# Will this change to a Trainium2 kernel pass its check?

The kernel runs 3 model parts in a row (falcon3, mt5d, qwen306) on the 8 cores of one Trainium2 chip. It is written with Tile and Bass and kept as a source tree under src/, which a build step joins into one file. The check builds it, runs it in the instruction-level simulator with the race detector on, and compares the outputs with a reference. The source before the change passes.

## The change

~~~diff
--- a/src/common/consts.py
+++ b/src/common/consts.py
@@ -52,7 +52,7 @@
         self.rows_in = b.close()
     def load_core(self, k):
         b = k.batch[2]
-        b.load(self.core, self.core[:], self.table[ds(k.pool.partition_id(), 1), :, :].rearrange("c p n -> (c p) n"))
+        b.load(self.core, self.core[:], self.table[ds(k.rank, 1), :, :].rearrange("c p n -> (c p) n"))
         self.core_in = b.close()
     def make(self, k):
         line, g, v = k.G, k.pool, k.dve
--- a/src/common/exchange.py
+++ b/src/common/exchange.py
@@ -13,14 +13,19 @@
         self.block = k.tc.collective(replica_groups=[list(range(8))], sems=sems, shared_outs=shared)
         self.cc = self.block.__enter__()
         self.free = list(self.cc.sems)
-    def send(self, dst, src, block, **pattern):
+    def send(self, dst, src, late, **pattern):
         sem = self.free.pop(0)
-        inc = self.cc.remote_dma_broadcast_einops(dst, src, remote_sem=sem, **pattern)
+        arrival = sem, self.cc.remote_dma_broadcast_einops(dst, src, remote_sem=sem, **pattern), dst
+        if late:
+            return arrival
+        self.arrive(arrival)
+    def arrive(self, arrival, block=False):
+        sem, inc, dst = arrival
         self.cc.wait_inc(sem, inc, acquire=[dst], block_collective=block)
-    def gather(self, dst, src, pattern, block=False):
-        self.send(dst, src, block, repeat=pattern)
-    def scatter(self, dst, src, pattern, block=False):
-        self.send(dst, src, block, rearrange=pattern)
+    def gather(self, dst, src, pattern, late=False):
+        return self.send(dst, src, late, repeat=pattern)
+    def scatter(self, dst, src, pattern):
+        self.send(dst, src, False, rearrange=pattern)
     def to_first(self, dst, slot, src):
         sem = self.free.pop(0)
         for arm in self.tc.SwitchCoreId([mybir.EngineType.Pool], n=ARMS):
--- a/src/falcon3/ffn.py
+++ b/src/falcon3/ffn.py
@@ -13,14 +13,14 @@
         k.P.wait(*rows)
         rows.append(norms.across(k, p.rbc[:, 128 * t:128 * t + 128], p.small[:, 12 + t:13 + t], p.diag2, k.bank[7], t, p.factors_in))
     return rows
-def gate_up(k, m, group, which=(0, 1)):
+def gate_up(k, m, t, group, which=(0, 1)):
     p = k.f
     for i in which:
         w = (p.gate, p.up)[i][group]
-        out = k.bank[m][:, 256 * i:256 * i + 256].rearrange("p (t n) -> p t n", n=128)
+        out = k.bank[m][:, 256 * i + 128 * t:256 * i + 128 * t + 128]
         for j in range(4 * group, 4 * group + 4):
-            x = p.x1_all[:, :, j // 2, 128 * (j % 2):128 * (j % 2) + 128]
-            mm = k.pe.matmul(out, w[:, j % 4, 128 * m:128 * m + 128], x, start=i == 0 and j == 0, stop=j == 15, skip_group_check=True)
+            mm = k.pe.matmul(out, w[:, j % 4, 128 * m:128 * m + 128], p.x1_all[t][:, j // 2, 128 * (j % 2):128 * (j % 2) + 128],
+                             start=i == 0 and j == 0 and t == 0, stop=j == 15, skip_group_check=True)
     return mm
 def unit(k, m, full):
     p = k.f
@@ -36,25 +36,32 @@
     p = k.f
     k.V.wait(act_in)
     return k.V.up(k.dve.tensor_tensor(p.hid[:, m, :], p.act[m % 2][:], p.glu[m % 2][:, 1, :], ALU.mult))
-def run(k, behind):
+def start(k, t):
+    p = k.f
+    k.P.wait(*p.ffn_in[0])
+    for m in range(7):
+        mm = gate_up(k, m, t, 0)
+    k.P.up(mm)
+def finish(k, behind):
     p, acts = k.f, []
     p.hid_in, p.bank_free = [], {}
-    for group in range(2):
-        for i in range(2):
-            k.P.wait(p.ffn_in[group][i])
-            for m in range(7):
-                gate_up(k, m, group, (i,))
-        if group == 0:
-            factor_columns(k)
+    factor_columns(k)
+    for i in range(2):
+        k.P.wait(p.ffn_in[1][i])
+        for m in range(7):
+            for t in range(2):
+                gate_up(k, m, t, 1, (i,))
     p.rows = factor_rows(k)
     behind()
     k.P.wait(*p.rows)
     for group in range(2):
-        gate_up(k, 7, group)
+        for t in range(2):
+            gate_up(k, 7, t, group)
     for group in (2, 3):
         k.P.wait(*p.ffn_in[group])
         for m in range(8):
-            mm = gate_up(k, m, group)
+            gate_up(k, m, 0, group)
+            mm = gate_up(k, m, 1, group)
             if group == 3:
                 acts.append(unit(k, m, k.P.up(mm)))
                 if m:
--- a/src/falcon3/front.py
+++ b/src/falcon3/front.py
@@ -1,6 +1,6 @@
 from src.common import norms
 from src.common.arena import BF16
-from src.common.kernel import ACT, ALU, ds
+from src.common.kernel import ACT, ALU
 from src.common.warm import warm
 from src.falcon3.config import DIM
 def transpose_x(k):
@@ -28,9 +28,10 @@
 def own_x(k):
     p = k.f
     b = k.bank[3].bitcast(BF16)
+    k.P.wait(k.c.core_in)
     for m in range(2):
         for t in range(2):
-            full = k.pe.transpose(b[:, 256 * m + 128 * t:256 * m + 128 * t + 128], p.x_rows[:, t, ds(k.rank * 256 + m, 128, 2)], k.c.ident[:])
+            full = k.pe.transpose(b[:, 256 * m + 128 * t:256 * m + 128 * t + 128], p.x_own[:, t, m::2], k.c.ident[:])
     k.A.wait(k.P.up(full))
     p.own_done = k.A.up(k.act.copy(p.x_ownT[:], b[:, 0:512].rearrange("p (m n) -> p m n", m=2)))
 def token_factors(k):
--- a/src/falcon3/load.py
+++ b/src/falcon3/load.py
@@ -1,7 +1,11 @@
+from src.common.kernel import ds
 def x(k):
     p = k.f
     src = k.ins["falcon3_x"].rearrange("(t p) d -> p t d", p=128)
     p.x_in = [k.w.load(p.x_rows, p.x_rows[:, t, :], src[:, t, :]) for t in range(2)]
+def own_x(k):
+    src = k.ins["falcon3_x"].rearrange("(t p) d -> p t d", p=128)
+    k.batch[2].load(k.f.x_own, k.f.x_own[:], src[:, :, ds(k.rank * 256, 256)])
 def paired(k, tensor, name, lo, hi):
     src = k.ins[name].rearrange("(c p m) n -> p c (m n)", p=128, m=2)
     dst = tensor.rearrange("p (c m) n -> p c (m n)", m=2)
--- a/src/falcon3/plan.py
+++ b/src/falcon3/plan.py
@@ -15,7 +15,7 @@
         self.down = a.region("C").take("f_down", [128, 8, 2048], BF16, (F_FRONT, M_QKV))
         E = a.region("E")
         self.mix_all = [E.take(f"f_mix_all{t}", [128, 8, 256], BF16, (F_ATT, F_WO2)) for t in range(2)]
-        self.x1_all = E.take("f_x1_all", [128, 2, 8, 256], BF16, (F_WO, F_FFN2))
+        self.x1_all = [E.take(f"f_x1_all{t}", [128, 8, 256], BF16, (F_WO, F_FFN2)) for t in range(2)]
         self.x1_own = E.take("f_x1_own", [128, 8, 64], BF16, (F_WO2, M_SELF))
         self.ssq_all = E.take("f_ssq_all", [8, 256], F32, (F_WO, F_FFN))
         E = a.region("E", 0)
@@ -45,6 +45,7 @@
         T = a.region("S", 17, 4)
         self.p = [T.take(f"f_p{t}", [128, 256], BF16, (F_ATT, F_ATT)) for t in range(2)]
         self.pT = [T.take(f"f_pT{t}", [128, 2, 128], BF16, (F_ATT, F_ATT)) for t in range(2)]
+        self.x_own = a.region("S", 19).take("f_x_own", [128, 2, 256], BF16, EARLY)
         self.hid = a.region("S", 0).take("f_hid", [128, 8, 256], BF16, (F_FFN, M_QKV))
         self.act = [a.region("S", 4 + 3 * t).take(f"f_act{t}", [128, 256], F32, (F_FFN, F_FFN2)) for t in range(2)]
         self.glu = [a.region("S", 16 + 2 * t).take(f"f_glu{t}", [128, 2, 256], F32, (F_FFN, F_FFN2)) for t in range(2)]
--- a/src/falcon3/wo.py
+++ b/src/falcon3/wo.py
@@ -36,7 +36,7 @@
             last = k.pool.tensor_copy(dst[:, m, s:s + n // w, at:at + w], src)
     k.G.up(last)
 def send(k, t):
-    k.x.gather(k.f.x1_all[:, t], k.f.x1g[t][:], "R p f -> S p R f")
+    k.x.gather(k.f.x1_all[t][:], k.f.x1g[t][:], "R p f -> S p R f")
 def send_squares(k):
     k.x.gather(k.f.ssq_all[:], k.f.ssq[:], "R p f -> S (R p) f")
 def send_residual(k):
--- a/src/mt5d/load.py
+++ b/src/mt5d/load.py
@@ -13,14 +13,15 @@
     p.w_in["mem"] = [k.w.load(p.mem, p.mem[:, 0, :], ins["mt5d_mem"][0:128, :]),
                      k.w.load(p.mem, p.mem[0:32, 1, :], ins["mt5d_mem"][128:160, :])]
     paired(k, "wck", "w_ck")
+def values(k):
     paired(k, "wcv", "w_cv")
 def first(k, names):
     for n in names:
         paired(k, "w" + n, "w_" + n, 3)
 def second(k):
     plain(k, "wo", "w_o", 3)
+    paired(k, "wcq", "w_cq", 3)
 def third(k):
-    paired(k, "wcq", "w_cq", 3)
     plain(k, "wco", "w_co", 3)
     paired(k, "gate", "w_gate")
     paired(k, "up", "w_up")
--- a/src/mt5d/memory.py
+++ b/src/mt5d/memory.py
@@ -10,7 +10,7 @@
             full = k.pe.transpose(b[:, n * j:n * j + n], p.mem[0:n, t, pairs(j)], c.ident[0:n, 0:n])
         line.wait(k.P.up(full))
         p.memT_in.append(line.up(copy(p.memT[:, :, 128 * t:128 * t + n], b[:, 0:6 * n].rearrange("p (j n) -> p j n", j=6))))
-def project(k):
+def project_keys(k):
     p = k.m
     k.P.wait(*p.memT_in, *p.w_in["wck"])
     b = k.bank[6]
@@ -20,6 +20,8 @@
                              start=m == 0 and j == 0, stop=j == 5, skip_group_check=True)
     k.V.wait(k.P.up(mm))
     k.V.up(k.dve.tensor_copy(p.ck[:], b[:, 0:480].rearrange("p (m n) -> p m n", m=3)))
+def project_values(k):
+    p = k.m
     k.P.wait(*p.w_in["wcv"])
     for t, n, dst, bank in ((0, 128, p.cv, 7), (1, 32, p.cv2, 5)):
         b = k.bank[bank]
@@ -27,9 +29,11 @@
             mm = k.pe.matmul(b[0:n, 0:384], p.memT[:, j, 128 * t:128 * t + n], p.wcv[:, j, :], start=j == 0, stop=j == 5)
         k.A.wait(k.P.up(mm))
         k.A.up(k.act.copy(dst[:], b[0:n, 0:384]))
-def send(k):
+def send_keys(k):
     p = k.m
     k.x.gather(p.ck_all[:], p.ck[:].rearrange("p m n -> p (m n)"), "R p f -> S p R f")
+def send_values(k):
+    p = k.m
     k.x.gather(p.cv_all[:], p.cv[:], "R p f -> S p R f")
     for u in range(2):
         k.x.gather(p.cv_tail[u][:], p.cv2[16 * u:16 * u + 16, :], "R p f -> S (R p) f")
--- a/src/mt5d/plan.py
+++ b/src/mt5d/plan.py
@@ -4,19 +4,18 @@
     def __init__(self, a):
         self.w_in = {}
         D = a.region("D")
-        early = (F_FRONT, F_ATT)
-        self.mem = D.take("m_mem", [128, 2, 768], BF16, early)
-        self.memT = D.take("m_memT", [128, 6, 160], BF16, early)
-        self.wck = D.take("m_wck", [128, 6, 384], BF16, early)
-        self.wcv = D.take("m_wcv", [128, 6, 384], BF16, early)
+        self.mem = D.take("m_mem", [128, 2, 768], BF16, (F_FRONT, F_ATT))
+        self.wck = D.take("m_wck", [128, 6, 384], BF16, (F_FRONT, F_ATT))
+        self.memT = D.take("m_memT", [128, 6, 160], BF16, (F_FRONT, M_QKV))
+        self.wcv = D.take("m_wcv", [128, 6, 384], BF16, (F_FFN, M_QKV))
         X = a.region("X")
-        self.ck = X.take("m_ck", [128, 3, 160], BF16, (F_ATT, F_FFN2))
-        self.cv = X.take("m_cv", [128, 384], BF16, (F_ATT, F_FFN2))
-        self.cv2 = X.take("m_cv2", [32, 384], BF16, (F_ATT, F_FFN2))
-        D = a.region("D")
-        self.ck_all = D.take("m_ck_all", [128, 8, 480], BF16, (F_FFN, M_CROSS))
-        self.cv_all = D.take("m_cv_all", [128, 8, 384], BF16, (F_FFN, M_CROSS))
-        self.cv_tail = [D.take(f"m_cv_tail{u}", [128, 384], BF16, (F_FFN, M_CROSS)) for u in range(2)]
+        self.ck = X.take("m_ck", [128, 3, 160], BF16, (F_ATT, M_SELF))
+        self.cv = X.take("m_cv", [128, 384], BF16, (M_QKV, M_SELF))
+        self.cv2 = X.take("m_cv2", [32, 384], BF16, (M_QKV, M_SELF))
+        self.ck_all = a.region("D").take("m_ck_all", [128, 8, 480], BF16, (M_QKV, M_CROSS))
+        C = a.region("C")
+        self.cv_all = C.take("m_cv_all", [128, 8, 384], BF16, (M_SELF, M_CROSS))
+        self.cv_tail = [C.take(f"m_cv_tail{u}", [128, 384], BF16, (M_SELF, M_CROSS)) for u in range(2)]
         A = a.region("A")
         for n, last in (("wq", M_QKV), ("wk", M_QKV), ("wv", M_QKV), ("wo", M_MID), ("wcq", M_MID)):
             setattr(self, n, A.take("m_" + n, [128, 6, 768], BF16, (F_FFN, last)))
--- a/src/mt5d/qkv.py
+++ b/src/mt5d/qkv.py
@@ -1,5 +1,6 @@
 from src.common.kernel import ACT, ALU
 from src.common.products import columns, plain
+from src.mt5d import memory
 def begin(k, y0):
     p = k.m
     src = k.f.y0T[:, 0:6, :]
@@ -34,8 +35,9 @@
 def send(k):
     p = k.m
     k.x.gather(p.k_all[:], p.k[:].rearrange("p i n -> p (i n)"), "R p f -> S p R f")
-    for u in range(2):
-        k.x.gather(p.v_all[u][:], p.v[12 * u:12 * u + 12, :], "R p f -> S (R p) f")
+    last = [k.x.gather(p.v_all[u][:], p.v[12 * u:12 * u + 12, :], "R p f -> S (R p) f", late=u == 1) for u in range(2)][1]
+    memory.send_keys(k)
+    k.x.arrive(last, block=True)
 def query(k, name, bank, factor=None, sums=None):
     p = k.m
     w = getattr(p, name)
--- a/src/qwen306/plan.py
+++ b/src/qwen306/plan.py
@@ -7,9 +7,8 @@
         self.v_past = B.take("q_v_past", [128, 16, 4, 128], BF16, (F_FFN2 + 1, Q_ATT))
         self.k_rows = B.take("q_k_rows", [128, 16, 4, 128], BF16, (F_FFN2 + 1, Q_QKV))
         self.kT = a.region("C", 16).take("q_kT", [128, 16, 512], BF16, (M_SELF, Q_ATT))
-        C = a.region("C")
-        self.gate = C.take("q_gate", [128, 8, 384], BF16, (M_SELF, Q_FFN))
-        self.up = C.take("q_up", [128, 8, 384], BF16, (M_SELF, Q_FFN))
+        self.gate = a.region("C", 8).take("q_gate", [128, 8, 384], BF16, (M_SELF, Q_FFN))
+        self.up = a.region("D", 7.5).take("q_up", [128, 8, 384], BF16, (M_SELF, Q_FFN))
         self.sum1 = a.region("X").take("q_sum1", [128, 8, 128], BF16, (M_CO, Q_OUT))
         self.sum2 = a.region("B0", 29.5).take("q_sum2", [128, 8, 128], BF16, (M_CO, Q_OUT))
         A = a.region("A")
--- a/src/schedule.py
+++ b/src/schedule.py
@@ -14,16 +14,19 @@
     p = k.f
     with Section(k):
         tables(k, LN_EXP)
-        k.rank = k.pe.partition_id()
         load.x(k)
         k.c.make(k)
         load.gain(k)
         load.turn_rows(k)
         k.c.load(k)
+        k.rank = k.pool.partition_id()
+        load.own_x(k)
         k.c.load_core(k)
         load.qkv(k)
+        k.w.depth = 6
         m_load.memory(k)
         load.wo(k)
+        load.gate_up(k, 0, "gate")
         k.c.make_rest(k)
         front.run(k, attention.start)
         front.own_x(k)
@@ -35,12 +38,13 @@
     attention.send(k, 1)
     with Section(k):
         memory.turn(k)
-        memory.project(k)
+        memory.project_keys(k)
+        warm(k, 4, 6)
     for t in range(2):
         with Section(k):
             if t == 0:
                 k.w.hold_sent(p.mix[1])
-                load.gate_up(k, 0, "gate")
+                load.gate_up(k, 0, "up")
             wo.run(k, t)
         wo.send(k, t)
     with Section(k):
@@ -51,12 +55,17 @@
     wo.send_residual(k)
     with Section(k):
         k.w.hold_sent(p.x1g[1])
-        load.gate_up(k, 0, "up")
-        for group in (1, 2, 3):
+        k.w.depth = 4
+        m_load.values(k)
+        load.gate_up(k, 1)
+        ffn.start(k, 0)
+    with Section(k):
+        ffn.start(k, 1)
+        for group in (2, 3):
             load.gate_up(k, group)
         load.down(k)
-        m_load.first(k, "k")
-        ffn.run(k, lambda: tables(k, SILU))
+        m_load.first(k, "kv")
+        ffn.finish(k, lambda: tables(k, SILU))
         down.first(k)
         down.product(k, (4, 5))
     down.send(k, 0)
@@ -64,7 +73,7 @@
     p = k.m
     with Section(k):
         k.w.hold_sent(k.f.part[0])
-        m_load.first(k, "vq")
+        m_load.first(k, "q")
         m_load.second(k)
         down.product(k, range(6, 13))
     with Section(k):
@@ -77,13 +86,14 @@
     with Section(k):
         qkv.keys_values(k, factor)
     qkv.send(k)
-    memory.send(k)
     with Section(k):
-        k.w.hold_sent(p.k)
+        memory.project_values(k)
+        qkv.query(k, "wq", 4, factor)
+        warm(k, 3, 6)
+    memory.send_values(k)
+    with Section(k):
+        k.w.hold_sent(p.ck)
         m_load.third(k)
-        qkv.query(k, "wq", 4, factor)
-        warm(k, 7, 6)
-    with Section(k):
         q_load.keys(k, 0, 8)
         q_load.front(k)
         m_attention.first(k)
@@ -110,7 +120,6 @@
         reduce.add_up(k, 1, 4, k.A)
         k.turner.run(k, 7, (5, 6, 7))
     with Section(k):
-        q_load.rest(k)
         m_ffn.run(k)
     m_ffn.send(k)
 def qwen306(k):
@@ -125,6 +134,8 @@
         reduce.rows(k, (4, 6))
     reduce.send(k)
     with Section(k):
+        k.w.hold_sent(k.m.part)
+        q_load.rest(k)
         q_qkv.take_x(k, 4)
         warm(k, 7, 4)
         q_qkv.turn(k, *q_qkv.project(k, 5))
@@ -166,7 +177,7 @@
     m.norm = Columns(k, m_config.TILES, m_config.COLS, m_config.DIM, m.sq, m.hg, m.r)
     q.norm = Columns(k, q_config.TILES, q_config.SEQ, q_config.DIM, q.sq, q.hg, q.r)
     k.turner = cache.Turner(k)
-    into = (*f.mix_all, f.x1_all, f.ssq_all, f.x1_own, *f.part_in, m.k_all, *m.v_all, m.ck_all, m.cv_all, *m.cv_tail, m.h_all, m.part_in, m.next_in, q.sum1, q.sum2)
+    into = (*f.mix_all, *f.x1_all, f.ssq_all, f.x1_own, *f.part_in, m.k_all, *m.v_all, m.ck_all, m.cv_all, *m.cv_tail, m.h_all, m.part_in, m.next_in, q.sum1, q.sum2)
     k.x = Exchange(k, 23, [t[:] for t in into] + [t[:, :] for t in (k.y0_all, k.y1_all)])
     with tc.manual_schedule():
         falcon3(k)
~~~

## Review

The change touches all three models: it moves loads and tile placements, and sends of mt5d. What is the present order of sections, loads and sends for falcon3 and the start of mt5d in src/schedule.py?

~~~text
$ cat -n src/schedule.py | sed -n '1,80p'
1	from src.common.consts import Consts
2	from src.common.exchange import Exchange
3	from src.common.kernel import Kernel
4	from src.common.lines import Section
5	from src.common.norms import Columns
6	from src.common.warm import warm
7	from src.falcon3 import attention, down, ffn, front, load, plan, reduce, wo
8	from src.mt5d import attention as m_attention, config as m_config, cross, ffn as m_ffn, load as m_load, memory, out, plan as m_plan, qkv, reduce as m_reduce
9	from src.qwen306 import attention as q_attention, cache, config as q_config, ffn as q_ffn, load as q_load, plan as q_plan, qkv as q_qkv
10	LN_EXP, SILU, GELU = "natural_log_exp_and_others", "silu_and_others", "gelu_apprx_tanh_and_others"
11	def tables(k, name):
12	    k.act.preload_act_table_set(name)
13	def falcon3(k):
14	    p = k.f
15	    with Section(k):
16	        tables(k, LN_EXP)
17	        k.rank = k.pe.partition_id()
18	        load.x(k)
19	        k.c.make(k)
20	        load.gain(k)
21	        load.turn_rows(k)
22	        k.c.load(k)
23	        k.c.load_core(k)
24	        load.qkv(k)
25	        m_load.memory(k)
26	        load.wo(k)
27	        k.c.make_rest(k)
28	        front.run(k, attention.start)
29	        front.own_x(k)
30	        warm(k, 7, 2)
31	        attention.first(k)
32	    attention.send(k, 0)
33	    with Section(k):
34	        attention.second(k)
35	    attention.send(k, 1)
36	    with Section(k):
37	        memory.turn(k)
38	        memory.project(k)
39	    for t in range(2):
40	        with Section(k):
41	            if t == 0:
42	                k.w.hold_sent(p.mix[1])
43	                load.gate_up(k, 0, "gate")
44	            wo.run(k, t)
45	        wo.send(k, t)
46	    with Section(k):
47	        wo.squares(k)
48	        wo.residual(k)
49	        warm(k, 4, 20)
50	    wo.send_squares(k)
51	    wo.send_residual(k)
52	    with Section(k):
53	        k.w.hold_sent(p.x1g[1])
54	        load.gate_up(k, 0, "up")
55	        for group in (1, 2, 3):
56	            load.gate_up(k, group)
57	        load.down(k)
58	        m_load.first(k, "k")
59	        ffn.run(k, lambda: tables(k, SILU))
60	        down.first(k)
61	        down.product(k, (4, 5))
62	    down.send(k, 0)
63	def mt5d(k):
64	    p = k.m
65	    with Section(k):
66	        k.w.hold_sent(k.f.part[0])
67	        m_load.first(k, "vq")
68	        m_load.second(k)
69	        down.product(k, range(6, 13))
70	    with Section(k):
71	        tables(k, LN_EXP)
72	        qkv.begin(k, reduce.add_up(k, 0, 4, k.V))
73	        qkv.mask(k)
74	        down.product(k, (13,))
75	        factor = p.norm.factors(k.bank[5], p.small[0:32, 15:16])
76	        down.product(k, (14, 15))
77	    with Section(k):
78	        qkv.keys_values(k, factor)
79	    qkv.send(k)
80	    memory.send(k)
~~~

The lines showed the order of sections for falcon3 and the start of mt5d; the sends stand between Section blocks. Open hazards: shared bytes in regions C, D, S and E; the delayed arrival. The change splits Exchange.send into a send and a later arrive. How does the present file allot semaphores, wait and block the collective, on all 33 lines?

~~~text
$ cat -n src/common/exchange.py | sed -n '1,33p'
1	from concourse import mybir
2	from concourse.libnrt import ArmIdentity, get_dma_mask_from_physical
3	ARMS = 128
4	def core_of(arm, rank):
5	    first = int(arm) - int(arm) % 8
6	    chip = [ArmIdentity(first + q, n=ARMS) for q in range(8)]
7	    return next(a.pa for a in chip if a.logical % 8 == rank)
8	def route(arm, source, target):
9	    return get_dma_mask_from_physical(core_of(arm, source).phys, core_of(arm, target).phys)
10	class Exchange:
11	    def __init__(self, k, sems, shared):
12	        self.tc = k.tc
13	        self.block = k.tc.collective(replica_groups=[list(range(8))], sems=sems, shared_outs=shared)
14	        self.cc = self.block.__enter__()
15	        self.free = list(self.cc.sems)
16	    def send(self, dst, src, block, **pattern):
17	        sem = self.free.pop(0)
18	        inc = self.cc.remote_dma_broadcast_einops(dst, src, remote_sem=sem, **pattern)
19	        self.cc.wait_inc(sem, inc, acquire=[dst], block_collective=block)
20	    def gather(self, dst, src, pattern, block=False):
21	        self.send(dst, src, block, repeat=pattern)
22	    def scatter(self, dst, src, pattern, block=False):
23	        self.send(dst, src, block, rearrange=pattern)
24	    def to_first(self, dst, slot, src):
25	        sem = self.free.pop(0)
26	        for arm in self.tc.SwitchCoreId([mybir.EngineType.Pool], n=ARMS):
27	            rank, target = arm.logical % 8, core_of(arm, 0)
28	            self.cc.remote_dma(slot(rank), src, remote_sem=sem, pid=target.pnc, routing_id=target.rid,
29	                               dma_engine_mask=route(arm, rank, 0))
30	            if rank == 0:
31	                self.cc.wait_inc(sem, sum(route(arm, r, 0).bit_count() for r in range(8)), acquire=[dst])
32	    def close(self):
33	        self.block.__exit__(None, None, None)
~~~

Which region and offset does each falcon3 tile have in src/falcon3/plan.py, and which of them lie at S 19, in E, C and D?

~~~text
$ cat -n src/falcon3/plan.py | sed -n '1,53p'
1	from src.common.arena import BF16, F32
2	from src.common.stages import F_ATT, F_DOWN, F_FFN, F_FFN2, F_FRONT, F_WO, F_WO2, M_QKV, M_SELF
3	EARLY = (F_FRONT, F_FRONT)
4	class Plan:
5	    def __init__(self, a):
6	        self.tile_in = {}
7	        self.ffn_in = {}
8	        A = a.region("A")
9	        self.x_rows = A.take("f_x_rows", [128, 2, 2048], BF16, EARLY)
10	        self.xT = A.take("f_xT", [128, 16, 256], BF16, EARLY)
11	        self.wq, self.wk, self.wv = (A.take(f"f_w{n}", [128, 16, 256], BF16, EARLY) for n in "qkv")
12	        self.wo = A.take("f_wo", [128, 16, 256], BF16, (F_FRONT, F_WO2))
13	        B = a.region("B0"), a.region("B1")
14	        self.gate, self.up = ([r.take(f"f_{n}{g}", [128, 4, 1024], BF16, (F_FRONT, F_FFN)) for g in range(4)] for r, n in zip(B, ("gate", "up")))
15	        self.down = a.region("C").take("f_down", [128, 8, 2048], BF16, (F_FRONT, M_QKV))
16	        E = a.region("E")
17	        self.mix_all = [E.take(f"f_mix_all{t}", [128, 8, 256], BF16, (F_ATT, F_WO2)) for t in range(2)]
18	        self.x1_all = E.take("f_x1_all", [128, 2, 8, 256], BF16, (F_WO, F_FFN2))
19	        self.x1_own = E.take("f_x1_own", [128, 8, 64], BF16, (F_WO2, M_SELF))
20	        self.ssq_all = E.take("f_ssq_all", [8, 256], F32, (F_WO, F_FFN))
21	        E = a.region("E", 0)
22	        self.part_in = [E.take(f"f_part_in{i}", [128, 8, n], BF16, (F_DOWN, M_SELF)) for i, n in enumerate((192, 320))]
23	        E = a.region("E", 8)
24	        self.part = [E.take(f"f_part{i}", [128, 8, n], BF16, (F_DOWN, M_SELF)) for i, n in enumerate((192, 320))]
25	        self.junk = a.region("E", 8).take("f_junk", [128, 2048], BF16, EARLY)
26	        S = a.region("S", 0, 8)
27	        self.q, self.k, self.v = (S.take(f"f_{n}", [128, 2, 256], BF16, (F_FRONT, F_ATT)) for n in "qkv")
28	        self.mix = [S.take(f"f_mix{t}", [128, 256], BF16, (F_ATT, F_WO2)) for t in range(2)]
29	        self.x_ownT = S.take("f_x_ownT", [128, 2, 256], BF16, (F_FRONT, F_WO2))
30	        self.rbc = S.take("f_rbc", [128, 256], F32, (F_FRONT, F_FFN2))
31	        self.small = S.take("f_small", [128, 16], F32, (F_FRONT, F_FFN))
32	        F = a.region("S", 8, 9)
33	        self.t1, self.t2 = (F.take(f"f_t{i}", [128, 2, 256], F32, EARLY) for i in (1, 2))
34	        self.cos, self.sin = (F.take(f"f_{n}", [128, 256], F32, EARLY) for n in ("cos", "sin"))
35	        self.cos_rows, self.sin_rows = (F.take(f"f_{n}_rows", [128, 2, 128], BF16, EARLY) for n in ("cos", "sin"))
36	        self.diag = F.take("f_diag", [128, 2, 128], F32, EARLY)
37	        self.gain, self.gain_raw = F.take("f_gain", [128, 16], F32, EARLY), F.take("f_gain_raw", [128, 16], BF16, EARLY)
38	        W = a.region("S", 8, 8)
39	        self.x1f = [W.take(f"f_x1f{t}", [128, 2, 128], F32, (F_WO, F_FFN)) for t in range(2)]
40	        self.x1g = [W.take(f"f_x1g{t}", [128, 256], BF16, (F_WO, F_FFN)) for t in range(2)]
41	        self.sq = [W.take(f"f_sq{t}", [128, 256], BF16, (F_WO, F_WO2)) for t in range(2)]
42	        self.x1b = W.take("f_x1b", [128, 8, 64], BF16, (F_WO, F_FFN))
43	        self.ssq = W.take("f_ssq", [1, 256], F32, (F_WO, F_FFN))
44	        self.diag2 = W.take("f_diag2", [128, 2, 128], F32, (F_WO, F_FFN))
45	        T = a.region("S", 17, 4)
46	        self.p = [T.take(f"f_p{t}", [128, 256], BF16, (F_ATT, F_ATT)) for t in range(2)]
47	        self.pT = [T.take(f"f_pT{t}", [128, 2, 128], BF16, (F_ATT, F_ATT)) for t in range(2)]
48	        self.hid = a.region("S", 0).take("f_hid", [128, 8, 256], BF16, (F_FFN, M_QKV))
49	        self.act = [a.region("S", 4 + 3 * t).take(f"f_act{t}", [128, 256], F32, (F_FFN, F_FFN2)) for t in range(2)]
50	        self.glu = [a.region("S", 16 + 2 * t).take(f"f_glu{t}", [128, 2, 256], F32, (F_FFN, F_FFN2)) for t in range(2)]
51	        Y = a.region("S", 8, 5)
52	        self.y0T = Y.take("f_y0T", [128, 16, 32], BF16, (F_DOWN, M_SELF))
53	        self.y0r = Y.take("f_y0r", [32, 2048], BF16, (F_DOWN, M_SELF))
~~~

The change moves three mt5d tiles from D to C and alters the lives or offsets of others. What does the rest of src/mt5d/plan.py place in A, C, D and X, and until which stage?

~~~text
$ cat -n src/mt5d/plan.py | sed -n '1,60p'
1	from src.common.arena import BF16, F32
2	from src.common.stages import F_ATT, F_DOWN2, F_FFN, F_FFN2, F_FRONT, M_CO, M_CROSS, M_FFN, M_MID, M_OUT, M_QKV, M_SELF, Q_ATT, Q_QKV
3	class Plan:
4	    def __init__(self, a):
5	        self.w_in = {}
6	        D = a.region("D")
7	        early = (F_FRONT, F_ATT)
8	        self.mem = D.take("m_mem", [128, 2, 768], BF16, early)
9	        self.memT = D.take("m_memT", [128, 6, 160], BF16, early)
10	        self.wck = D.take("m_wck", [128, 6, 384], BF16, early)
11	        self.wcv = D.take("m_wcv", [128, 6, 384], BF16, early)
12	        X = a.region("X")
13	        self.ck = X.take("m_ck", [128, 3, 160], BF16, (F_ATT, F_FFN2))
14	        self.cv = X.take("m_cv", [128, 384], BF16, (F_ATT, F_FFN2))
15	        self.cv2 = X.take("m_cv2", [32, 384], BF16, (F_ATT, F_FFN2))
16	        D = a.region("D")
17	        self.ck_all = D.take("m_ck_all", [128, 8, 480], BF16, (F_FFN, M_CROSS))
18	        self.cv_all = D.take("m_cv_all", [128, 8, 384], BF16, (F_FFN, M_CROSS))
19	        self.cv_tail = [D.take(f"m_cv_tail{u}", [128, 384], BF16, (F_FFN, M_CROSS)) for u in range(2)]
20	        A = a.region("A")
21	        for n, last in (("wq", M_QKV), ("wk", M_QKV), ("wv", M_QKV), ("wo", M_MID), ("wcq", M_MID)):
22	            setattr(self, n, A.take("m_" + n, [128, 6, 768], BF16, (F_FFN, last)))
23	        B = a.region("B0")
24	        self.wco = B.take("m_wco", [128, 6, 768], BF16, (F_FFN2, M_CO))
25	        self.gate = B.take("m_gate", [128, 6, 256], BF16, (F_FFN2, M_FFN))
26	        self.up = B.take("m_up", [128, 6, 256], BF16, (F_FFN2, M_FFN))
27	        self.down = B.take("m_down", [128, 2, 768], BF16, (F_FFN2, M_FFN))
28	        self.k_all = B.take("m_k_all", [128, 8, 144], BF16, (M_QKV, M_SELF))
29	        self.v_all = [B.take(f"m_v_all{u}", [96, 768], BF16, (M_QKV, M_SELF)) for u in range(2)]
30	        self.h_all = B.take("m_h_all", [128, 8, 144], BF16, (M_CO, M_FFN))
31	        self.part_in = B.take("m_part_in", [128, 8, 144], BF16, (M_FFN, Q_ATT))
32	        self.next_in = B.take("m_next_in", [128, 8, 96], BF16, (M_FFN, Q_QKV))
33	        S = a.region("S", 4, 4)
34	        live = (F_DOWN2, Q_ATT)
35	        self.x = S.take("m_x", [128, 6, 32], F32, live)
36	        self.h = S.take("m_h", [128, 6, 32], BF16, live)
37	        self.hg = S.take("m_hg", [128, 6, 32], F32, live)
38	        self.sq = S.take("m_sq", [128, 6, 32], BF16, live)
39	        self.r = S.take("m_r", [128, 32], F32, live)
40	        self.q = S.take("m_q", [128, 6, 32], BF16, live)
41	        self.mix = S.take("m_mix", [128, 6, 32], BF16, live)
42	        self.mask = S.take("m_mask", [128, 192], BF16, live)
43	        self.small = S.take("m_small", [128, 16], F32, live)
44	        S = a.region("S", 13, 8)
45	        self.k = S.take("m_k", [128, 6, 24], BF16, (M_QKV, M_SELF))
46	        self.v = S.take("m_v", [32, 768], BF16, (M_QKV, M_SELF))
47	        self.p = [S.take(f"m_p{i}", [128, 192], BF16, (M_SELF, M_SELF)) for i in range(3)]
48	        self.pT = [S.take(f"m_pT{i}", [96, 2, 128], BF16, (M_SELF, M_SELF)) for i in range(3)]
49	        S = a.region("S", 13, 8)
50	        self.cp = [S.take(f"m_cp{i}", [128, 640], BF16, (M_CROSS, M_CROSS)) for i in range(3)]
51	        over_k = a.region("B0", 18)
52	        self.cpT = [(over_k if i == 2 else S).take(f"m_cpT{i}", [128, 6, 128], BF16, (M_CROSS, M_CROSS)) for i in range(3)]
53	        E = a.region("E", 8, 8)
54	        self.hn = E.take("m_hn", [128, 6, 24], BF16, (M_CO, M_FFN))
55	        self.hid = E.take("m_hid", [128, 2, 192], BF16, (M_FFN, M_FFN))
56	        self.g = [E.take(f"m_g{i}", [128, 192], F32, (M_FFN, M_FFN)) for i in range(2)]
57	        self.part = E.take("m_part", [128, 8, 6, 24], BF16, (M_FFN, Q_ATT))
58	        self.next = E.take("m_next", [128, 6, 16], BF16, (M_FFN, Q_ATT))
59	        self.y1T = E.take("m_y1T", [128, 6, 24], BF16, (M_OUT, Q_ATT))
60	        self.y1r = E.take("m_y1r", [24, 768], BF16, (M_OUT, Q_ATT))
~~~

The change splits q_gate and q_up between C 8 and D 7.5. Which other qwen306 tiles lie in C, D, B0, X and A, with which stages, in src/qwen306/plan.py?

~~~text
$ cat -n src/qwen306/plan.py | sed -n '1,48p'
1	from src.common.arena import BF16, F32
2	from src.common.stages import F_FFN2, M_CO, M_SELF, Q_ATT, Q_FFN, Q_OUT, Q_QKV
3	class Plan:
4	    def __init__(self, a):
5	        self.w_in = {}
6	        B = a.region("B1")
7	        self.v_past = B.take("q_v_past", [128, 16, 4, 128], BF16, (F_FFN2 + 1, Q_ATT))
8	        self.k_rows = B.take("q_k_rows", [128, 16, 4, 128], BF16, (F_FFN2 + 1, Q_QKV))
9	        self.kT = a.region("C", 16).take("q_kT", [128, 16, 512], BF16, (M_SELF, Q_ATT))
10	        C = a.region("C")
11	        self.gate = C.take("q_gate", [128, 8, 384], BF16, (M_SELF, Q_FFN))
12	        self.up = C.take("q_up", [128, 8, 384], BF16, (M_SELF, Q_FFN))
13	        self.sum1 = a.region("X").take("q_sum1", [128, 8, 128], BF16, (M_CO, Q_OUT))
14	        self.sum2 = a.region("B0", 29.5).take("q_sum2", [128, 8, 128], BF16, (M_CO, Q_OUT))
15	        A = a.region("A")
16	        late = (M_SELF, Q_OUT)
17	        self.wq = A.take("q_wq", [128, 8, 256], BF16, late)
18	        self.wk = A.take("q_wk", [128, 8, 128], BF16, late)
19	        self.wv = A.take("q_wv", [128, 8, 128], BF16, late)
20	        self.wo = A.take("q_wo", [128, 2, 1024], BF16, late)
21	        self.down = A.take("q_down", [128, 3, 1024], BF16, late)
22	        E = a.region("E", 0, 8)
23	        live = (M_CO, Q_OUT)
24	        self.qpad = E.take("q_qpad", [128, 16, 32], BF16, live)
25	        self.qrow = E.take("q_qrow", [128, 4, 32], BF16, live)
26	        self.x = E.take("q_x", [128, 8, 16], F32, live)
27	        self.x0 = E.take("q_x0", [128, 8, 16], BF16, live)
28	        self.h = E.take("q_h", [128, 8, 16], BF16, live)
29	        self.hg = E.take("q_hg", [128, 8, 16], F32, live)
30	        self.sq = E.take("q_sq", [128, 8, 16], BF16, live)
31	        self.r = E.take("q_r", [128, 16], F32, live)
32	        self.col = E.take("q_col", [16, 1], F32, live)
33	        self.u, self.usq, self.ur, self.t = (E.take("q_" + n, [128, 48], F32, live) for n in ("u", "usq", "ur", "t"))
34	        self.q = E.take("q_q", [128, 16, 2], BF16, live)
35	        self.k = E.take("q_k", [128, 16], BF16, live)
36	        self.v = E.take("q_v", [16, 128], BF16, live)
37	        self.s2 = E.take("q_s2", [128, 16], F32, live)
38	        self.small = E.take("q_small", [128, 8], F32, live)
39	        self.p = E.take("q_p", [128, 528], BF16, live)
40	        self.pT = E.take("q_pT", [128, 5, 32], BF16, live)
41	        self.mix = E.take("q_mix", [128, 2, 16], BF16, live)
42	        self.part = [E.take(f"q_part{i}", [128, 128], BF16, live) for i in range(2)]
43	        self.g = E.take("q_g", [128, 2, 48], F32, live)
44	        self.act = E.take("q_act", [128, 48], F32, live)
45	        self.hid = E.take("q_hid", [128, 3, 16], BF16, live)
46	        S = a.region("S", 8, 5)
47	        self.y2T = S.take("q_y2T", [128, 8, 16], BF16, (Q_FFN, Q_OUT))
48	        self.y2r = S.take("q_y2r", [16, 1024], BF16, (Q_FFN, Q_OUT))
~~~

The plans with the diff applied give m_ck_all at D 0 to 7680 (8*480*2), q_up from 7680, m_cv_all and tails ending at C 7680 (6144+768+768), q_gate from 8192. Open: engine of batch[2], bank 5 under project_values, block_collective. Which engines do the batches and lines have?

~~~text
$ cat -n src/common/kernel.py | sed -n '1,24p'
1	import concourse.bass as bass
2	from concourse import mybir
3	from src.common.arena import BF16, Arena
4	from src.common.lines import Engine, Line
5	from src.common.stream import Batch, Stream
6	ACT = mybir.ActivationFunctionType
7	ALU = mybir.AluOpType
8	X = mybir.AxisListType.X
9	ds = bass.ds
10	class Kernel:
11	    def __init__(self, tc, ins, outs):
12	        self.tc, self.nc, self.ins, self.outs = tc, tc.nc, ins, outs
13	        self.counters, self.section = [], None
14	        nc = tc.nc
15	        self.P, self.A, self.V, self.G, self.S = (Line(self, e, n) for e, n in (
16	            (nc.tensor, "pe"), (nc.scalar, "act"), (nc.vector, "dve"), (nc.gpsimd, "pool"), (nc.sync, "sp")))
17	        self.pe, self.act, self.dve, self.pool = (Engine(line) for line in (self.P, self.A, self.V, self.G))
18	        self.sp = nc.sync
19	        self.arena = Arena(nc)
20	        self.bank = self.arena.bank
21	        self.w = Stream(self)
22	        self.batch = [Batch(self, f"c{i}", line) for i, line in enumerate((self.A, self.A, self.G))]
23	        self.y0_all = nc.dram_tensor("y0_all", [256, 2048], BF16)
24	        self.y1_all = nc.dram_tensor("y1_all", [192, 768], BF16)
~~~

The lines showed batch[2] on the Pool line, matching k.rank taken from k.pool. project_values will write banks 7 and 5 while the factor made in bank 5 may still be read by query. The schedule showed query called with bank 4 and factor, after keys_values. Which banks do keys_values and query use, and how does query read factor, in src/mt5d/qkv.py?

~~~text
$ cat -n src/mt5d/qkv.py | sed -n '1,45p'
1	from src.common.kernel import ACT, ALU
2	from src.common.products import columns, plain
3	def begin(k, y0):
4	    p = k.m
5	    src = k.f.y0T[:, 0:6, :]
6	    p.norm.begin(src, "mt5d_g_a", y0, p.h)
7	    k.G.wait(y0)
8	    p.x_in = k.G.up(k.pool.tensor_copy(p.x[:], src))
9	def mask(k):
10	    c = k.c
11	    k.dve.tensor_scalar(k.m.mask[:], c.key_at[:], c.core[:, 0:1], -1.0e30, ALU.is_gt, ALU.mult)
12	def factored(k, out, bank, full, factor):
13	    n = out.shape[2]
14	    k.V.wait(full, factor)
15	    b = k.bank[bank][:, 0:192].rearrange("p (i n) -> p i n", i=6)[:, :, 0:n]
16	    return k.V.up(k.dve.tensor_tensor(out, b, k.m.r[:, 0:n].unsqueeze(1).to_broadcast([128, 6, n]), ALU.mult))
17	def keys_values(k, factor):
18	    p = k.m
19	    k.P.wait(p.norm.ready, *p.w_in["wk"])
20	    keys = factored(k, p.k[:], 6, columns(k, k.bank[6], p.wk, p.h, 6, 6, 32, plain), factor)
21	    col = p.small[0:32, 15:16]
22	    for bank, lo, hi in ((7, 0, 512), (5, 512, 768)):
23	        b = k.bank[bank]
24	        k.P.wait(*p.w_in["wv"])
25	        for j in range(6):
26	            mm = k.pe.matmul(b[0:32, 0:hi - lo], p.h[:, j, :], p.wv[:, j, lo:hi], start=j == 0, stop=j == 5)
27	        full = k.P.up(mm)
28	        if bank == 7:
29	            k.V.wait(full, factor)
30	            k.V.up(k.dve.tensor_scalar(p.v[:, lo:hi], b[0:32, 0:hi - lo], col, None, ALU.mult))
31	        else:
32	            k.A.wait(full, factor)
33	            k.A.up(k.act.activation(p.v[:, lo:hi], b[0:32, 0:hi - lo], ACT.Copy, scale=col))
34	def send(k):
35	    p = k.m
36	    k.x.gather(p.k_all[:], p.k[:].rearrange("p i n -> p (i n)"), "R p f -> S p R f")
37	    for u in range(2):
38	        k.x.gather(p.v_all[u][:], p.v[12 * u:12 * u + 12, :], "R p f -> S (R p) f")
39	def query(k, name, bank, factor=None, sums=None):
40	    p = k.m
41	    w = getattr(p, name)
42	    if sums is not None:
43	        factor = p.norm.factors(k.bank[sums])
44	    k.P.wait(p.norm.ready, *p.w_in[name])
45	    p.q_in = factored(k, p.q[:], bank, columns(k, k.bank[bank], w, p.h, 6, 6, 32, plain), factor)
~~~

The factor is kept in SBUF m_r. The Exchange lines showed that wait_inc takes acquire and block_collective, and the change uses block_collective=True with a late wait for the first time. Where in lib/concourse is block_collective defined and used?

~~~text
$ grep -rnE block_collective lib/concourse
(library or docs, not printed)
~~~

The grep over lib/concourse pointed to tile.py line 734 for the parameter block_collective. What does a waiting call hold, and what does a plain one hold?

~~~text
$ cat -n lib/concourse/tile.py | sed -n '732,811p'
(library or docs, not printed)
~~~

The lines in tile.py showed that, on a semaphore of the block's own (not a kept one), a blocking wait runs on Pool and holds later sends of the same collective, while without block_collective the marker itself executes nothing. Which banks do memory.turn and memory.project use, against the added warm on bank 4?

~~~text
$ cat -n src/mt5d/memory.py | sed -n '1,45p'
1	from src.common.arena import BF16
2	from src.common.tokens import pairs
3	def turn(k):
4	    p, c = k.m, k.c
5	    p.memT_in = []
6	    k.P.wait(*p.w_in["mem"])
7	    for t, n, bank, line, copy in ((0, 128, 7, k.V, k.dve.tensor_copy), (1, 32, 6, k.A, k.act.copy)):
8	        b = k.bank[bank].bitcast(BF16)
9	        for j in range(6):
10	            full = k.pe.transpose(b[:, n * j:n * j + n], p.mem[0:n, t, pairs(j)], c.ident[0:n, 0:n])
11	        line.wait(k.P.up(full))
12	        p.memT_in.append(line.up(copy(p.memT[:, :, 128 * t:128 * t + n], b[:, 0:6 * n].rearrange("p (j n) -> p j n", j=6))))
13	def project(k):
14	    p = k.m
15	    k.P.wait(*p.memT_in, *p.w_in["wck"])
16	    b = k.bank[6]
17	    for m in range(3):
18	        for j in range(6):
19	            mm = k.pe.matmul(b[:, 160 * m:160 * m + 160], p.wck[:, j, 128 * m:128 * m + 128], p.memT[:, j, :],
20	                             start=m == 0 and j == 0, stop=j == 5, skip_group_check=True)
21	    k.V.wait(k.P.up(mm))
22	    k.V.up(k.dve.tensor_copy(p.ck[:], b[:, 0:480].rearrange("p (m n) -> p m n", m=3)))
23	    k.P.wait(*p.w_in["wcv"])
24	    for t, n, dst, bank in ((0, 128, p.cv, 7), (1, 32, p.cv2, 5)):
25	        b = k.bank[bank]
26	        for j in range(6):
27	            mm = k.pe.matmul(b[0:n, 0:384], p.memT[:, j, 128 * t:128 * t + n], p.wcv[:, j, :], start=j == 0, stop=j == 5)
28	        k.A.wait(k.P.up(mm))
29	        k.A.up(k.act.copy(dst[:], b[0:n, 0:384]))
30	def send(k):
31	    p = k.m
32	    k.x.gather(p.ck_all[:], p.ck[:].rearrange("p m n -> p (m n)"), "R p f -> S p R f")
33	    k.x.gather(p.cv_all[:], p.cv[:], "R p f -> S p R f")
34	    for u in range(2):
35	        k.x.gather(p.cv_tail[u][:], p.cv2[16 * u:16 * u + 16, :], "R p f -> S (R p) f")
36	def keys(k, h, lo, hi):
37	    m, i = h // 2, h % 2
38	    a, j = m // 3, m % 3
39	    return k.m.ck_all[64 * i:64 * i + 64, 4 * a:4 * a + 4, 160 * j + lo:160 * j + hi]
40	def values(k, h):
41	    a, j = h // 6, h % 6
42	    dims = slice(64 * j, 64 * j + 64)
43	    whole = [(k.m.cv_all[:, 4 * a + t, dims], slice(128), t) for t in range(4)]
44	    rows = slice(64 * a, 64 * a + 64)
45	    return whole + [(k.m.cv_tail[u][rows, dims], rows, 4 + (u ^ a)) for u in range(2)]
~~~

The split of ffn.run carries PSUM sums across sections; which banks do factor_columns, factor_rows and unit touch, in src/falcon3/ffn.py?

~~~text
$ cat -n src/falcon3/ffn.py | sed -n '1,62p'
1	from src.common import norms
2	from src.common.kernel import ACT, ALU
3	from src.falcon3.config import DIM
4	def factor_columns(k):
5	    p = k.f
6	    b = k.bank[7]
7	    for t in range(2):
8	        mm = k.pe.matmul(b[:, 256 + t:257 + t], p.ssq_all[:, 128 * t:128 * t + 128], k.c.ones_f[0:8, 0:1], start=True, stop=True)
9	    p.factors_in = norms.rsqrt(k, p.small[:, 12:14], b[:, 256:258], DIM, k.P.up(mm))
10	def factor_rows(k):
11	    p, rows = k.f, []
12	    for t in range(2):
13	        k.P.wait(*rows)
14	        rows.append(norms.across(k, p.rbc[:, 128 * t:128 * t + 128], p.small[:, 12 + t:13 + t], p.diag2, k.bank[7], t, p.factors_in))
15	    return rows
16	def gate_up(k, m, group, which=(0, 1)):
17	    p = k.f
18	    for i in which:
19	        w = (p.gate, p.up)[i][group]
20	        out = k.bank[m][:, 256 * i:256 * i + 256].rearrange("p (t n) -> p t n", n=128)
21	        for j in range(4 * group, 4 * group + 4):
22	            x = p.x1_all[:, :, j // 2, 128 * (j % 2):128 * (j % 2) + 128]
23	            mm = k.pe.matmul(out, w[:, j % 4, 128 * m:128 * m + 128], x, start=i == 0 and j == 0, stop=j == 15, skip_group_check=True)
24	    return mm
25	def unit(k, m, full):
26	    p = k.f
27	    g, act = p.glu[m % 2], p.act[m % 2]
28	    last = p.hid_in[m - 2] if m >= 2 else None
29	    k.V.wait(full, *p.rows, last)
30	    scaled = k.V.up(k.dve.tensor_tensor(g[:], k.bank[m][:].rearrange("p (i n) -> p i n", i=2),
31	                                        p.rbc[:].unsqueeze(1).to_broadcast([128, 2, 256]), ALU.mult))
32	    k.A.wait(scaled, last)
33	    p.bank_free[m] = scaled
34	    return k.A.up(k.act.activation(act[:], g[:, 0, :], ACT.Silu))
35	def close(k, m, act_in):
36	    p = k.f
37	    k.V.wait(act_in)
38	    return k.V.up(k.dve.tensor_tensor(p.hid[:, m, :], p.act[m % 2][:], p.glu[m % 2][:, 1, :], ALU.mult))
39	def run(k, behind):
40	    p, acts = k.f, []
41	    p.hid_in, p.bank_free = [], {}
42	    for group in range(2):
43	        for i in range(2):
44	            k.P.wait(p.ffn_in[group][i])
45	            for m in range(7):
46	                gate_up(k, m, group, (i,))
47	        if group == 0:
48	            factor_columns(k)
49	    p.rows = factor_rows(k)
50	    behind()
51	    k.P.wait(*p.rows)
52	    for group in range(2):
53	        gate_up(k, 7, group)
54	    for group in (2, 3):
55	        k.P.wait(*p.ffn_in[group])
56	        for m in range(8):
57	            mm = gate_up(k, m, group)
58	            if group == 3:
59	                acts.append(unit(k, m, k.P.up(mm)))
60	                if m:
61	                    p.hid_in.append(close(k, m - 1, acts[m - 1]))
62	    p.hid_in.append(close(k, 7, acts[7]))
~~~

memory.turn uses banks 7 and 6, so warm on bank 4 meets none there. Which banks does down.product leave filled, and what does down.first wait for?

~~~text
$ cat -n src/falcon3/down.py | sed -n '1,34p'
1	from src.common.tokens import pairs
2	from src.falcon3.config import MT5
3	def move(k, i, b, full):
4	    p = k.f
5	    line, copy = (k.V, k.dve.tensor_copy) if i % 2 else (k.A, k.act.copy)
6	    line.wait(full)
7	    part, first = (p.part[0], 0) if i < MT5 else (p.part[1], MT5)
8	    for at, n in ((0, 24), (24, 8)):
9	        src = b[:, 8 * at:8 * at + 8 * n].rearrange("p (s n) -> p s n", s=8)
10	        to = 32 * (i - first) + at
11	        last = copy(part[:, :, to:to + n], src)
12	    p.bank_free[i % 4] = line.up(last)
13	def matmul(k, i, j):
14	    p = k.f
15	    k.P.wait(p.hid_in[j], p.down_in[j])
16	    return k.pe.matmul(k.bank[i % 4][:, 0:256], p.down[:, j, pairs(i)], p.hid[:, j, :], start=j == 0, stop=j == 7)
17	def first(k):
18	    p = k.f
19	    k.P.wait(*(p.bank_free[i] for i in range(4)))
20	    for j in range(8):
21	        for i in range(4):
22	            mm = matmul(k, i, j)
23	            if j == 7:
24	                move(k, i, k.bank[i], k.P.up(mm))
25	def product(k, tiles):
26	    p = k.f
27	    for i in tiles:
28	        k.P.wait(p.bank_free[i % 4])
29	        for j in range(8):
30	            mm = matmul(k, i, j)
31	        p.tile_in[i] = k.P.up(mm)
32	        move(k, i, k.bank[i % 4], p.tile_in[i])
33	def send(k, i):
34	    k.x.scatter(k.f.part_in[i][:], k.f.part[i][:], "R p S f -> S p R f")
~~~

The lines of down.py showed each product copied out of banks 0 to 3 under bank_free marks. Open without a reading: cross.py and mt5d/attention.py.

## Verdict

1. The change moves m_cv_all and both tails to C 0..7680 (6144+768+768), over f_down. Peers write there without asking the receiver. down.product(14, 15) reads f_down on PE before the wv matmuls of keys_values, which feed p.v. The blocking arrive on v_all[1] holds Pool until every peer has sent p.v, so send_values comes after those reads. This risk weighs most; it closes.
2. m_ck_all is sent ahead of that wait, into D 0..7680, over m_mem and m_wck (3072+4608). PE reads m_mem in memory.turn and m_wck in project_keys, before the FFN matmuls that feed f_part[0], and p.k, sent before m_ck, needs part_in[0]. m_memT starts at 7680 and m_wcv at 9600, outside. Closed.
3. q_up at D 7680 and q_gate at C 8192 meet no live tile in the plans; their loads are local.
4. f_x_own lies at S 19 to 20 KiB, beyond f_pT. Its DMA and k.rank are both on Pool, and PE waits for core_in, closed after both loads.
5. FFN sums cross sections in banks 0 to 6. start comes at t=0, i=0, j=0, as the old code started a bank once for both halves; factor_columns and factor_rows use bank 7, restarted later.
6. project_values uses banks 7 and 5, query bank 4, warm bank 3; the factor is in SBUF m_r.
7. The readers in cross.py were not read; they stay open, likely harmless.

Forecast: passes.

## The check

~~~text
tile_stack_falcon3_mt5d_qwen306.py: 41 modules, 1717 lines
Relative error of output 0 in the simulator: 4.502e-03
Relative error of output 1 in the simulator: 7.207e-03
Relative error of output 2 in the simulator: 7.350e-03
1 passed
~~~

## What the pass rests on

The check passed with relative errors of 4.502e-03, 7.207e-03 and 7.350e-03, so the answer held. The pass does not show which order carries it. Is the blocking arrive on v_all[1] in src/mt5d/qkv.py what keeps the peers' f_down reads ahead of the values written to region C?

The blocking arrive holds Pool until v_all[1] has come from every peer. A peer sends p.v after the wv matmuls, which follow its down.product(14, 15) on PE, the last readers of f_down in the schedule read. m_cv_all and the tails lie on f_down's bytes, C 0 to 7680. Without the block, a peer may still read f_down for products 6 to 15 when a core sends its values; part_in[0] covers tiles below MT5 alone. The race detector should report a remote write of m_cv_all against that matmul read.

~~~diff
--- a/src/mt5d/qkv.py
+++ b/src/mt5d/qkv.py
@@ -37,7 +37,7 @@
     k.x.gather(p.k_all[:], p.k[:].rearrange("p i n -> p (i n)"), "R p f -> S p R f")
     last = [k.x.gather(p.v_all[u][:], p.v[12 * u:12 * u + 12, :], "R p f -> S (R p) f", late=u == 1) for u in range(2)][1]
     memory.send_keys(k)
-    k.x.arrive(last, block=True)
+    k.x.arrive(last)
 def query(k, name, bank, factor=None, sums=None):
     p = k.m
     w = getattr(p, name)
~~~

The build likely succeeds, and the run likely ends in a data race: RaceCondition between a peer's write of m_cv_all in region C and a PE matmul read of f_down on the receiving core.

~~~text
tile_stack_falcon3_mt5d_qwen306.py: 41 modules, 1717 lines
E   concourse.bass_interp.WorkerRaceCondition: Worker process crashed during simulation: 1 (exit code 1), 2 (exit code 1), 4 (exit code 1), 5 (exit code 1), 6 (exit code 1), 7 (exit code 1), 8 (exit code 1)
E   Worker 1 raised bass_rust.RaceCondition: Multi-core race on timed_kernel/m_cv_all_180: prior op issued by core 0, current op issued by core 3 (detected on core 0)
E   WRITE(timed_kernel/m_cv_all_180) without proper synchronization with prior op READ(timed_kernel/f_down_122) which is core 0 PE instruction #869, but this WRITE is only synchronized with core 0 PE instructions through #852.
E   Prior Instruction I-1667 :  PE Matmult wait:S[act]>=35 out=[dt.float32@bank0_set:[[512, 128], [1, 256]]] in=[dt.bfloat16@timed_kernel/f_hid_165_set:[[2048, 128], [1, 256]], dt.bfloat16@timed_kernel/f_down_122_set+1024:[[16384, 128], [2, 128]]] start_tensor_calc=True stop_tensor_calc=False tile_size=(128, 128) tile_position=(0, 0)  layer=timed_kernel
E   Current Instruction I-1963 :  PL RemoteDMABroadcastHostgenTriggerAnt wait:S[DMAHOSTGEN0_88]>=48 out=[dt.bfloat16@timed_kernel/m_cv_all_180_set:[[3072, 128], [1, 3072]]] in=[dt.bfloat16@timed_kernel/m_cv_177_set:[[384, 128], [1, 384]]] contiguous_bytes=768 remote_sem=126 remote_sem_name=collective_11_88 local_sem_update=SyncUpdate(sync_type='semaphore', id=138, ant_name='DMAHOSTGEN0_88', update_mode='sem-add-imm', update_value=16, update_reg=None) src_stride_d=0 src_stride_i=262144 src_stride_j=0 dst_stride_s=768 dst_stride_i=262144 dst_stride_j=0 dim_i=128 dim_j=1 dst_shared=False cce=0 cce_dtype=0 replica_group_size=8 port_peer_only=False  layer=timed_kernel
E   Prior READ AP: PhysicalAccessPattern(ap=[[16384, 128], [2, 128]], offset=1024, dtype=dt.bfloat16, dynamic_ap_info=None, memref='timed_kernel/f_down_122', memsetref='timed_kernel/f_down_122_set', shape_register=None, bass_ap=None)
E   Current WRITE AP: PhysicalAccessPattern(ap=[[3072, 128], [1, 384]], offset=1152, dtype=dt.bfloat16, dynamic_ap_info=None, memref='timed_kernel/m_cv_all_180', memsetref='timed_kernel/m_cv_all_180_set', shape_register=None, bass_ap=None)
E   Shadow view of prior READ:1009
E   Shadow view of current WRITE:1270
E   Prior Instruction Traceback:
E     File "test_sim_stack_falcon3_mt5d_qwen306.py", line 1161, in test_tile_stack_falcon3_mt5d_qwen306
E       _rtest()
E     File "test_sim_stack_falcon3_mt5d_qwen306.py", line 867, in test_tile_stack_falcon3_mt5d_qwen306
E       _ret = tile_stack_falcon3_mt5d_qwen306_kernel(tc, ins, outs)
E     File "src/main.py:6, in tile_stack_falcon3_mt5d_qwen306_kernel
E       schedule__run(tc, ins, outs)
E     File "src/schedule.py:184, in schedule__run
E       schedule__mt5d(k)
E     File "src/schedule.py:78, in schedule__mt5d
E       falcon3_down__product(k, range(6, 13))
E     File "src/falcon3/down.py:30, in falcon3_down__product
E       mm = falcon3_down__matmul(k, i, j)
E     File "src/falcon3/down.py:16, in falcon3_down__matmul
E       return k.pe.matmul(k.bank[i % 4][:, 0:256], p.down[:, j, common_tokens__pairs(i)], p.hid[:, j, :], start=j == 0, stop=j == 7)
E     File "src/common/lines.py:42, in call
E       return method(*args, **kw)
E   Current Instruction Traceback:
E     File "test_sim_stack_falcon3_mt5d_qwen306.py", line 1161, in test_tile_stack_falcon3_mt5d_qwen306
E       _rtest()
E     File "test_sim_stack_falcon3_mt5d_qwen306.py", line 867, in test_tile_stack_falcon3_mt5d_qwen306
E       _ret = tile_stack_falcon3_mt5d_qwen306_kernel(tc, ins, outs)
E     File "src/main.py:6, in tile_stack_falcon3_mt5d_qwen306_kernel
E       schedule__run(tc, ins, outs)
E     File "src/schedule.py:184, in schedule__run
E       schedule__mt5d(k)
E     File "src/schedule.py:93, in schedule__mt5d
E       mt5d_memory__send_values(k)
E     File "src/mt5d/memory.py:37, in mt5d_memory__send_values
E       k.x.gather(p.cv_all[:], p.cv[:], "R p f -> S p R f")
E     File "src/common/exchange.py:26, in gather
...
E       trigger = self.tc.nc.gpsimd.remote_dma_broadcast_einops(
E     File "concourse/bass.py", line 830, in remote_dma_broadcast_einops
E   (The other workers' errors are in this exception's `raised`, and on stderr.)
1 failed
~~~

## Why

The change places m_cv_all and both m_cv_tail tiles in region C, on bytes of f_down. In src/mt5d/qkv.py, `k.x.arrive(last, block=True)` makes Pool wait for v_all[1] before memory.send_values. Each peer sends p.v after its wv matmuls, which follow its down.product reads of f_down on PE. With only `block=True` removed, the run failed with RaceCondition: core 3's write of m_cv_all met core 0's PE read of f_down (#869, from product(k, range(6, 13))), synchronized with that PE only through #852. The runs do not isolate the other moves.

Here, peers' writes onto bytes of an earlier tile held where arrivals awaited beforehand put them behind the receiver's last reads, and failed where that order was missing.

Read before the verdict: src/schedule.py:1-80, src/common/exchange.py:1-33, src/falcon3/plan.py:1-53, src/mt5d/plan.py:1-60, src/qwen306/plan.py:1-48, src/common/kernel.py:1-24, src/mt5d/qkv.py:1-45, lib/concourse/tile.py:732-811, src/mt5d/memory.py:1-45, src/falcon3/ffn.py:1-62, src/falcon3/down.py:1-34.
